# Will this change to a Trainium2 kernel pass its check?

The kernel runs 3 model parts in a row (loftr, wavlm, wan) on the 8 cores of one Trainium2 chip. It is written with Tile and Bass and kept as a source tree under src/, which a build step joins into one file. The check builds it, runs it in the instruction-level simulator with the race detector on, and compares the outputs with a reference. The source before the change passes.

## The change

~~~diff
--- a/src/common/consts.py
+++ b/src/common/consts.py
@@ -21,7 +21,6 @@
     ("vecs2", [128, 104], F32, "CK", 6848),
     ("rows2", [128, 128], BF16, "WF", 7680),
     ("eye", [128, 128], F32, "AC", 0),
-    ("zero", [128, 768], BF16, "WM", 9216),
     ("table", [128, TABLE - 128], F32, "AC", 20864),
 ]
 def table_data():
--- a/src/common/root.py
+++ b/src/common/root.py
@@ -7,8 +7,7 @@
         src = zero[:, :].unsqueeze(1).to_broadcast([128, self.rows * 8 // 128, 768])
         lane.up(engine.dma_start(out=dst, in_=src), 16)
         lane.holds(self.all, zero)
-    def send(self, x, src, after):
-        x.after(after)
+    def send(self, x, src):
         x.direct([self.all[:, :, :]], lambda rank: [(self.all[rank, :, :], src[:, :])], lambda rank: [0], "root")
     def store(self, engine, out, first=0, rows=None):
         rows = rows or self.rows
--- a/src/loftr/front.py
+++ b/src/loftr/front.py
@@ -16,7 +16,7 @@
     s.at["percore"] = s.load(k["percore"][:, :], ins["percore"][bass.ds(me * 128, 128), :], k["percore"])
     for name in ("k", "v", "q"):
         s.tiles(("l", name), t["l_w" + name], ins["loftr_w_" + name])
-        if name == "k":
+        if name == "q":
             s.at["table"] = s.load(k["table"][:, :], ins["table"][:, 128:], k["table"])
     for lane, vectors in ((s.rows, (("g_a", 0), ("b_a", 6))), (s.small, (("g_m", 12), ("b_m", 18)))):
         for name, row in vectors:
--- a/src/loftr/layer.py
+++ b/src/loftr/layer.py
@@ -8,7 +8,6 @@
 def opening(h, s, k, t, ins):
     nc = h.nc
     with h.section("loftr_front", [*s.ring, s.small, s.rows]):
-        nc.gpsimd.memset(k["zero"][:, :], 0.0)
         nc.gpsimd.memset(t["l_qa"][:, :, :], 0.0)
         nc.gpsimd.memset(t["l_qb"][:, :, :], 0.0)
         nc.gpsimd.memset(t["l_sm"][:, :, 80:128], 0.0)
@@ -39,7 +38,7 @@
         h.dve.holds(*_names(t, "xT", "c", "sq", "rs", "n", "h", "kT", "e1", "v1", "send"), *used)
         h.dve.holds(*(k[n] for n in ("ident", "ones", "vecs")))
         h.act.holds(*_names(t, "c", "sq", "e1", "v1", "knat", "send", "n", "h"), k["vecs"], *used)
-        h.pool.holds(*_names(t, "qa", "qb", "sm"), *(k[n] for n in ("flip", "swap", "causal", "pick80", "pick64", "earlier", "every", "percore", "cols", "table", "eye", "zero")))
+        h.pool.holds(*_names(t, "qa", "qb", "sm"), *(k[n] for n in ("flip", "swap", "causal", "pick80", "pick64", "earlier", "every", "percore", "cols", "table", "eye")))
 def queries(h, k, t):
     with h.section("loftr_queries"):
         front.queries(h, k, t)
--- a/src/schedule.py
+++ b/src/schedule.py
@@ -33,12 +33,10 @@
     ins["percore"] = nc.inline_tensor(consts.per_core_data().reshape(8 * 128, consts.PER_CORE), name="percore_in")[:, :]
     y0, y1 = Rows(nc, "y0_all", NA + NB, BF16), Rows(nc, "y1_all", NA, BF16)
     loftr.opening(h, s, k, l, ins)
-    with s.block(h, "stream_loftr", small=[s.late, s.bias]):
+    with s.block(h, "stream_loftr", small=[s.late]):
         wan_loads.mem_rows(s, n, ins)
         wan_loads.cross_columns(s, n, ins)
         wan_loads.bias_rows(s.late, nc.sync, n, ins)
-        for rows in (y0, y1):
-            rows.clear(s.bias, nc.sync, k["zero"])
     wavlm.zeros(h, k, w)
     x.scatter((l["l_got"][:, :], l["l_send"][:, :]), pattern=ROWS)
     with s.block(h, "stream_loftr_o", gate=l["l_got"]):
@@ -83,7 +81,6 @@
         wan_loads.mod_columns(h, s, n, ins, 1)
     wavlm.feed_forward(h, k, w)
     x.scatter(*((flat(w[f"w_parts{c}"]), flat(w[f"w_part{c}"])) for c in range(2)))
-    y0.send(x, l["l_ynat"], w["w_parts1"][:, :, :, :])
     wan.rope_tables(h, k, n)
     wan.fold(h, n, range(3, 6))
     wan.keep_warm(h, k, 8)
@@ -117,10 +114,14 @@
     with s.block(h, "stream_last", gate=n["n_recv"]):
         wan_loads.square(s, n, ins, "co", range(0, 4))
     wan.token_stages(h, k, n, w)
-    with s.block(h, "stream_ffn"):
+    with s.block(h, "stream_ffn", small=[s.bias]):
         wan_loads.feed_forward(s, n, ins)
+        for rows in (y0, y1):
+            rows.clear(s.bias, nc.sync, n["n_zero"])
     x.gather(*((flat(n[f"n_hg{c}"]), flat3(n[f"n_h3{c}"])) for c in range(4)))
-    y1.send(x, w["w_ynat"], n["n_hg3"][:, :, :, :])
+    x.after(n["n_hg3"][:, :, :, :])
+    y0.send(x, l["l_ynat"])
+    y1.send(x, w["w_ynat"])
     gate = nc.sync.keepalive_nop([nc.sync.lower_ap(n["n_hg3"][:, :, :, :])])
     with tc.issue_after(gate.ins):
         y0.store(nc.sync, outs[0][0 : 8 * NA, :], 0, NA)
--- a/src/wan/layer.py
+++ b/src/wan/layer.py
@@ -88,8 +88,9 @@
         h.dve.holds(*_names(t, "rk", "rq", "rot", "p", "neg", "tot", "pT", "send", "bslot"), k["percore"], *h.bank)
 def zeros(h, t):
     with h.section("wan_zeros"):
+        h.nc.gpsimd.memset(t["n_zero"][:, :], 0.0)
         h.pool.up(h.nc.gpsimd.memset(t["n_q2p"][:, :, 1:3, :], 0.0))
-        h.pool.holds(t["n_q2p"])
+        h.pool.holds(t["n_q2p"], t["n_zero"])
 def token_stages(h, k, t, w):
     with h.section("wan_tokens"):
         x2b = tokens.output(h, k, t, w["w_y"][:, :, :])
--- a/src/wan/plan.py
+++ b/src/wan/plan.py
@@ -70,6 +70,7 @@
     ("n_rs", [128, 64], F32, "AC", 22528),
     ("n_hid", [112, 5, 512], BF16, "WM", 18432),
     ("n_y", [128, 12, 64], BF16, "AC", 0),
+    ("n_zero", [128, 768], BF16, "AC", 33472),
     ("n_ynat0", [64, 768], BF16, "AC", 3072),
     ("n_ynat1", [64, 768], BF16, "AC", 4608),
     ("n_yall0", [64, 8, 768], BF16, "WM", 0),
~~~

## Review

The change moves the clearing of y0 and y1 from the stream_loftr block to stream_ffn, with a new zero tile n_zero at AC 33472, and moves y0.send behind n_hg3. This read is to show what the schedule orders around those places.

~~~text
$ cat -n src/schedule.py | sed -n '1,80p'
1	from src.common import consts
2	from src.common.arena import Arena, BF16
3	from src.common.exchange import ROWS, Exchange
4	from src.common.lanes import Hands, Lane
5	from src.common.root import Rows
6	from src.common.stream import Stream
7	from src.loftr import front as loftr_front
8	from src.loftr import layer as loftr
9	from src.loftr import plan as loftr_plan
10	from src.loftr.config import NA, NB
11	from src.wan import layer as wan
12	from src.wan import loads as wan_loads
13	from src.wan import plan as wan_plan
14	from src.wavlm import layer as wavlm
15	from src.wavlm import plan as wavlm_plan
16	from src.wavlm import qkv as wavlm_loads
17	from src.wavlm.exchange import window
18	def flat(t, pattern="p a b c -> p a (b c)"):
19	    return t[:, :, :, :].rearrange(pattern)
20	def flat3(t):
21	    return t[:, :, :].rearrange("p a b -> p (a b)")
22	def run(tc, ins, outs):
23	    nc = tc.nc
24	    arena = Arena(nc)
25	    h = Hands(tc)
26	    s = Stream(tc)
27	    x = Exchange(tc)
28	    s.small, s.rows, s.late, s.bias = (Lane(tc, None, n) for n in ("small", "rows", "late", "bias"))
29	    k = arena.plan(consts.ROWS)
30	    l, w, n = arena.plan(loftr_plan.ROWS), arena.plan(wavlm_plan.ROWS), arena.plan(wan_plan.ROWS)
31	    ins = {name: v[:] for name, v in ins.items()}
32	    ins["table"] = nc.inline_tensor(consts.table_data(), name="table_in")[:, :]
33	    ins["percore"] = nc.inline_tensor(consts.per_core_data().reshape(8 * 128, consts.PER_CORE), name="percore_in")[:, :]
34	    y0, y1 = Rows(nc, "y0_all", NA + NB, BF16), Rows(nc, "y1_all", NA, BF16)
35	    loftr.opening(h, s, k, l, ins)
36	    with s.block(h, "stream_loftr", small=[s.late, s.bias]):
37	        wan_loads.mem_rows(s, n, ins)
38	        wan_loads.cross_columns(s, n, ins)
39	        wan_loads.bias_rows(s.late, nc.sync, n, ins)
40	        for rows in (y0, y1):
41	            rows.clear(s.bias, nc.sync, k["zero"])
42	    wavlm.zeros(h, k, w)
43	    x.scatter((l["l_got"][:, :], l["l_send"][:, :]), pattern=ROWS)
44	    with s.block(h, "stream_loftr_o", gate=l["l_got"]):
45	        loftr_front.later_loads(s, l, ins, ("o",))
46	    loftr.queries(h, k, l)
47	    loftr.prefix(h, k, l)
48	    x.scatter((l["l_pab"][:, :], l["l_pre"][:, :]), pattern=ROWS)
49	    loftr.inside(h, k, l)
50	    wan.mem_columns(h, k, n)
51	    with s.block(h, "stream_wavlm", gate=l["l_pab"], small=[s.late, s.bias]):
52	        loftr_front.later_loads(s, l, ins, ("mup", "mdown"))
53	        wavlm_loads.bias_loads(s.bias, nc.sync, w, ins)
54	        wavlm_loads.loads(s, w, ins, ("k", "v", "q"))
55	        wavlm_loads.small_loads(h, s.late, nc.sync, k, w, ins)
56	        wan_loads.vector_rows(h, s.late, nc.sync, k["rows2"], ins)
57	    loftr.closing(h, k, l, n)
58	    loftr.feed_forward(h, k, l)
59	    wavlm.project(h, s, k, w, l["l_y"], l["l_y"][:, :, 0:NA])
60	    window(x, w)
61	    loftr.rows_out(h, k, l)
62	    wan.keep_warm(h, k, 16)
63	    with s.block(h, "stream_raw", gate=w["w_vn"], small=[s.late]):
64	        wavlm_loads.loads(s, w, ins, ("o",))
65	        wan_loads.mod_columns(h, s, n, ins, 0)
66	        wavlm_loads.ffn_loads(s, w, ins)
67	        wan_loads.slot_columns(h, s, n, ins)
68	        wan_loads.late_small(h, s.late, nc.sync, n, ins)
69	    wavlm.attention(h, k, w)
70	    wavlm.vector_table(h, k, w)
71	    wan.cond(h, k, n)
72	    wan.modulation(h, k, n, 0)
73	    x.gather((n["n_modg0"][:, :].rearrange("p (r c) -> p r c", r=8), n["n_msend0"][:, :]))
74	    wavlm.close_attention(h, k, w, l["l_y"], l["l_y"][:, :, 0:NA])
75	    x.gather(*((flat(w[f"w_xg{c}"]), flat3(w[f"w_nb{c}"])) for c in range(2)))
76	    wan.spread(h, k, n)
77	    wan.fold(h, n, range(0, 3))
78	    wan.keep_warm(h, k, 14)
79	    x.after(w["w_xg1"][:, :, :, :])
80	    x.gather((n["n_kv2g"][:, :, :, :, :].rearrange("p r t a c -> p r (t a c)"), flat3(n["n_kvs2"][:, :, :, :].rearrange("p t a c -> p t (a c)"))),
~~~

Those lines show the clear used lane s.bias in stream_loftr, and the blocks that name s.bias are stream_loftr and stream_wavlm. This read is to show the rest of the schedule: where wan.zeros, stream_ffn and the two stores stand.

~~~text
$ cat -n src/schedule.py | sed -n '80,145p'
80	    x.gather((n["n_kv2g"][:, :, :, :, :].rearrange("p r t a c -> p r (t a c)"), flat3(n["n_kvs2"][:, :, :, :].rearrange("p t a c -> p t (a c)"))),
81	             stream="quiet")
82	    with s.block(h, "stream_mod", gate=w["w_xg1"]):
83	        wan_loads.mod_columns(h, s, n, ins, 1)
84	    wavlm.feed_forward(h, k, w)
85	    x.scatter(*((flat(w[f"w_parts{c}"]), flat(w[f"w_part{c}"])) for c in range(2)))
86	    y0.send(x, l["l_ynat"], w["w_parts1"][:, :, :, :])
87	    wan.rope_tables(h, k, n)
88	    wan.fold(h, n, range(3, 6))
89	    wan.keep_warm(h, k, 8)
90	    with s.block(h, "stream_cq3", gate=w["w_parts1"]):
91	        wan_loads.square(s, n, ins, "cq", range(3, 4))
92	        wan_loads.square(s, n, ins, "cq", range(0, 1))
93	    wavlm.finish(h, k, w)
94	    wan.input_norm(h, k, n, w)
95	    x.gather((flat(n["n_ng"]), flat3(n["n_wn"])))
96	    wan.modulation(h, k, n, 1)
97	    x.gather((n["n_modg1"][:, :].rearrange("p (r c) -> p r c", r=8), n["n_msend1"][:, :]))
98	    wan.normal_keys(h, k, n)
99	    x.settle("quiet")
100	    wan.turn_keys(h, k, n)
101	    wan.keep_warm(h, k, 4)
102	    with s.block(h, "stream_cq1", gate=n["n_ng"]):
103	        wan_loads.square(s, n, ins, "cq", range(1, 3))
104	        wan_loads.square(s, n, ins, "o", range(0, 2))
105	    wan.queries_keys(h, k, n)
106	    x.gather((n["n_sg"][:, :], n["n_srow"][:, :]), pattern="R p f -> S (R p) f")
107	    wan.values_rope(h, k, n)
108	    wan.keep_warm(h, k, 6, bank=5)
109	    with s.block(h, "stream_co", gate=n["n_sg"]):
110	        wan_loads.square(s, n, ins, "o", range(2, 4))
111	    wan.self_attention(h, k, n)
112	    x.scatter((flat(n["n_recv"]), flat(n["n_send"])))
113	    wan.keep_warm(h, k, 14)
114	    wan.spread_rest(h, n)
115	    wan.zeros(h, n)
116	    wavlm.rows_out(h, k, w)
117	    with s.block(h, "stream_last", gate=n["n_recv"]):
118	        wan_loads.square(s, n, ins, "co", range(0, 4))
119	    wan.token_stages(h, k, n, w)
120	    with s.block(h, "stream_ffn"):
121	        wan_loads.feed_forward(s, n, ins)
122	    x.gather(*((flat(n[f"n_hg{c}"]), flat3(n[f"n_h3{c}"])) for c in range(4)))
123	    y1.send(x, w["w_ynat"], n["n_hg3"][:, :, :, :])
124	    gate = nc.sync.keepalive_nop([nc.sync.lower_ap(n["n_hg3"][:, :, :, :])])
125	    with tc.issue_after(gate.ins):
126	        y0.store(nc.sync, outs[0][0 : 8 * NA, :], 0, NA)
127	        y0.store(nc.sync, outs[0][8 * NA :, :], NA, NB)
128	        y1.store(nc.sync, outs[1][:, :])
129	    wan.keep_warm(h, k, 12)
130	    x.settle_all()
131	    wan.feed_forward(h, k, n)
132	    x.scatter(*((flat(n[f"n_parts{c}"]), flat(n[f"n_part{c}"])) for c in range(4)))
133	    wan.finish(h, k, n)
134	    yall = [n[f"n_yall{b}"] for b in range(2)]
135	    x.direct([y[:, :, :] for y in yall], lambda rank: [(y[:, rank, :], n[f"n_ynat{b}"][:, :]) for b, y in enumerate(yall)],
136	             lambda rank: [0], "root")
137	    x.settle_all()
138	    for b, y in enumerate(yall):
139	        dst = outs[2][:, b * 768 : b * 768 + 768].rearrange("(r p) f -> p r f", p=NA)
140	        (nc.sync, nc.scalar)[b].dma_start(out=dst, in_=y[:, :, :])
~~~

The earlier lines did not show the exchange. This read is to show how src/common/exchange.py builds direct, gather and after, and which semaphores and tiles order a send against the clear of the destination.

~~~text
$ cat -n src/common/exchange.py | sed -n '1,80p'
1	from contextlib import ExitStack
2	from src.common.direct import send_all
3	ALL = [list(range(8))]
4	RING = 8
5	STREAMS = 3
6	GATHER, SCATTER, ROWS = "R p f -> S p R f", "R p S f -> S p R f", "R (S p) f -> S (R p) f"
7	class Exchange:
8	    def __init__(self, tc):
9	        self.tc, self.last, self.open, self.taken, self.turn = tc, None, {}, 0, 0
10	    def settle_all(self):
11	        for stream in list(self.open):
12	            self.settle(stream)
13	    def settle(self, stream):
14	        if stream in self.open:
15	            cc, slot, count, sources, _ = self.open.pop(stream)
16	            cc.wait_inc(slot, count, acquire_for_writing=sources, block_collective=True)
17	    def _take(self, slots, stream):
18	        self.settle(stream)
19	        self.taken += slots
20	        for other in [o for o, sends in self.open.items() if self.taken - sends[-1] > RING]:
21	            self.settle(other)
22	    def _sends(self, pairs, stream=None, **how):
23	        tc = self.tc
24	        if stream is None:
25	            stream = self.turn % STREAMS
26	            self.turn += 1
27	        with ExitStack() as stack:
28	            if self.last is not None:
29	                stack.enter_context(tc.issue_after(self.last))
30	            self._take(len(pairs) + 1, stream)
31	            outs = [dst for dst, _ in pairs]
32	            cc = stack.enter_context(tc.collective(replica_groups=ALL, shared_outs=outs, sems=len(pairs) + 1, stream=stream))
33	            *slots, sent = cc.sems
34	            incs = [
35	                cc.remote_dma_broadcast_einops(dst, src, remote_sem=got, local_sem=sent, **how)
36	                for got, (dst, src) in zip(slots, pairs)
37	            ]
38	            for got, inc, (dst, _) in zip(slots, incs, pairs):
39	                cc.wait_inc(got, inc, acquire=[dst])
40	            own = tc.nc.gpsimd.remote_dma_broadcast_local_sem_inc * len(pairs)
41	            self.open[stream] = (cc, sent, own, [src for _, src in pairs], self.taken - len(pairs) - 1)
42	            self.last = cc.last_trigger.ins
43	    def gather(self, *pairs, pattern=GATHER, stream=None):
44	        self._sends(pairs, stream=stream, repeat=pattern)
45	    def scatter(self, *pairs, pattern=SCATTER):
46	        self._sends(pairs, rearrange=pattern)
47	    def after(self, arrived):
48	        pool = self.tc.nc.gpsimd
49	        with self.tc.issue_after(self.last):
50	            gate = pool.keepalive_nop([pool.lower_ap(arrived)])
51	        self.last = gate.ins
52	    def direct(self, outs, parcels, targets, stream):
53	        tc = self.tc
54	        with ExitStack() as stack:
55	            if self.last is not None:
56	                stack.enter_context(tc.issue_after(self.last))
57	            self._take(len(outs) + 1, stream)
58	            cc = stack.enter_context(tc.collective(
59	                replica_groups=ALL, shared_outs=outs, sems=len(outs) + 1, stream=stream, alternate_barrier_sems=True))
60	            send_all(tc, cc, parcels, targets, outs)
~~~

The earlier lines did not show the lanes. This read is to show what up, holds and section in src/common/lanes.py count and which waits they place.

~~~text
$ cat -n src/common/lanes.py | sed -n '1,80p'
1	from contextlib import contextmanager
2	LN_EXP, GELU = "natural_log_exp_and_others", "gelu_apprx_tanh_and_others"
3	class Lane:
4	    def __init__(self, tc, engine, name):
5	        self.e, self.sem, self.n, self.held = engine, tc.alloc_semaphore(name), 0, []
6	    def up(self, ins, by=1):
7	        ins.then_inc(self.sem, by)
8	        self.n += by
9	        return self.n
10	    def then(self, ins):
11	        self.wait(self, self.up(ins))
12	        return self.n
13	    def wait(self, lane, count):
14	        if count:
15	            self.e.wait_ge(lane.sem, count)
16	    def holds(self, *tensors, at=None):
17	        self.held.append((at, [t[:] for t in tensors]))
18	class Hands:
19	    def __init__(self, tc):
20	        self.tc, self.nc = tc, tc.nc
21	        nc = tc.nc
22	        self.pe, self.act, self.dve, self.pool = (
23	            Lane(tc, e, n) for e, n in ((nc.tensor, "pe"), (nc.scalar, "act"), (nc.vector, "dve"), (nc.gpsimd, "pool"))
24	        )
25	        self.sp = Lane(tc, nc.sync, "sp")
26	        self.lanes = [self.pe, self.act, self.dve, self.pool, self.sp]
27	        self._me = {}
28	        self.bank = [nc.alloc_psum_tensor(f"bank{i}", [128, 512]) for i in range(8)]
29	    def me(self, engine):
30	        key = str(engine.engine)
31	        if key not in self._me:
32	            self._me[key] = engine.partition_id()
33	        return self._me[key]
34	    def table(self, name):
35	        self.nc.scalar.preload_act_table_set(name)
36	    @contextmanager
37	    def section(self, name, extra=()):
38	        done = {}
39	        lanes = [*self.lanes, *extra]
40	        for lane in lanes:
41	            lane.n, lane.held = 0, []
42	        with self.tc.tile_critical(name=name, done=done):
43	            yield
44	            for lane in lanes:
45	                assert lane.n or not lane.held, f"{name}: {lane.sem} holds tensors but never counts"
46	                if lane.n:
47	                    done[(lane.sem, lane.n)] = []
48	                for at, tensors in lane.held:
49	                    done.setdefault((lane.sem, at or lane.n), []).extend(tensors)
~~~

The reads showed the ordering parts of the exchange and the lanes. Hazards: l_ynat overwritten before a late y0.send; n_zero at AC 33472 sharing bytes; remote writes against the clear; two root directs back to back; settle order. This read asks for all rows of the wan plan, to find tiles over the bytes of l_ynat and over bytes 33472 to 35008.

~~~text
$ cat -n src/wan/plan.py | sed -n '1,80p'
1	from src.common.arena import BF16, F32
2	ROWS = [
3	    ("n_wmod0", [128, 12, 384], BF16, "W1", 36864),
4	    ("n_wmod1", [128, 12, 768], BF16, "W1", 46080),
5	    *((f"n_wo{q}", [128, 3, 1536], BF16, "W1", 9216 * q) for q in range(4)),
6	    *((f"n_wcq{q}", [128, 3, 1536], BF16, "W1", 36864 + 9216 * q) for q in range(4)),
7	    *((f"n_wco{q}", [128, 3, 1536], BF16, "W2", 9216 * q) for q in range(4)),
8	    ("n_wup", [128, 12, 560], BF16, "W1", 0),
9	    ("n_wdown", [112, 5, 1536], BF16, "W1", 13440),
10	    *((f"n_hg{c}", [128, 8, 3, 64], BF16, "W1", 36864 + 3072 * c) for c in range(4)),
11	    *((f"n_part{c}", [128, 8, 3, 64], BF16, "W1", 49152 + 3072 * c) for c in range(4)),
12	    *((f"n_parts{c}", [128, 8, 3, 64], BF16, "W1", 61440 + 3072 * c) for c in range(4)),
13	    ("n_raw", [128, 12, 3, 256], BF16, "W1", 0),
14	    ("n_wckv", [128, 12, 384], BF16, "WM", 18432),
15	    ("n_wf", [128, 6, 6, 128], BF16, "WF", 0),
16	    ("n_mem", [128, 2, 1536], BF16, "W2", 36864),
17	    ("n_memT", [128, 12, 256], BF16, "W2", 27648),
18	    ("n_junk", [128, 1536], BF16, "AC", 33472),
19	    ("n_junk32", [128, 2, 3, 128], F32, "W2", 30720),
20	    ("n_kvs2", [128, 2, 2, 192], BF16, "WM", 12288),
21	    ("n_kv2g", [128, 8, 2, 2, 192], BF16, "WM", 0),
22	    ("n_k2T", [128, 12, 256], BF16, "WM", 12288),
23	    ("n_modg0", [128, 24], F32, "CK", 15456),
24	    ("n_modg1", [128, 48], F32, "CK", 15552),
25	    ("n_mods", [128, 72], F32, "CK", 15744),
26	    ("n_sc", [128, 12], BF16, "CK", 16032),
27	    ("n_mod0", [128, 12], BF16, "CK", 16064),
28	    ("n_bslot", [128, 8], F32, "CK", 16096),
29	    ("n_btmp", [128, 6], F32, "CK", 16320),
30	    ("n_msend0", [128, 3], F32, "CK", 16160),
31	    ("n_msend1", [128, 6], F32, "CK", 16192),
32	    ("n_gg", [128, 12], F32, "CK", 16224),
33	    ("n_r2", [128, 2], F32, "CK", 16288),
34	    ("n_bias", [12, 4, 128], BF16, "CK", 7264),
35	    ("n_bckv", [1, 384], BF16, "CK", 5152),
36	    ("n_wn", [128, 6, 64], BF16, "AC", 29888),
37	    ("n_ng", [128, 8, 6, 64], BF16, "W2", 18432),
38	    ("n_csn", [128, 12, 64], BF16, "W1", 64512),
39	    ("n_dup", [128, 12, 128], BF16, "W2", 24576),
40	    ("n_cs", [128, 2, 768], BF16, "WM", 24576),
41	    ("n_kq", [128, 1792], BF16, "AC", 0),
42	    ("n_rot", [128, 1792], BF16, "AC", 3584),
43	    ("n_sqr", [128, 2, 512], BF16, "AC", 7168),
44	    ("n_t1", [128, 2, 512], BF16, "AC", 9216),
45	    ("n_t2", [128, 2, 512], BF16, "AC", 33472),
46	    ("n_rk", [128, 512], F32, "AC", 11264),
47	    ("n_p", [128, 3, 512], BF16, "AC", 13312),
48	    ("n_v", [128, 4, 256], BF16, "AC", 16384),
49	    ("n_pT", [128, 4, 768], BF16, "WM", 18432),
50	    ("n_srow", [1, 1024], BF16, "AC", 25280),
51	    ("n_sg", [8, 1024], BF16, "AC", 31424),
52	    ("n_neg", [128, 6], F32, "AC", 23296),
53	    ("n_tot", [128, 6], F32, "AC", 23328),
54	    ("n_rq", [128, 6], F32, "AC", 23360),
55	    ("n_send", [128, 8, 2, 64], BF16, "AC", 18432),
56	    ("n_recv", [128, 8, 2, 64], BF16, "AC", 20480),
57	    ("n_mixB", [128, 4, 64], BF16, "AC", 22784),
58	    ("n_x2", [128, 12, 64], F32, "W2", 36864),
59	    ("n_x2b", [128, 12, 64], BF16, "W2", 39936),
60	    ("n_x3", [128, 12, 64], F32, "W2", 41472),
61	    ("n_x3b", [128, 12, 64], BF16, "W2", 44544),
62	    ("n_q2p", [128, 6, 4, 64], BF16, "AC", 0),
63	    ("n_p2", [128, 6, 256], BF16, "AC", 3072),
64	    ("n_pT2", [128, 12, 128], BF16, "AC", 6144),
65	    ("n_cmix", [128, 12, 64], BF16, "AC", 9216),
66	    ("n_c", [128, 12, 64], F32, "AC", 10752),
67	    ("n_sq", [128, 12, 64], BF16, "AC", 13824),
68	    ("n_n", [128, 12, 64], BF16, "AC", 15360),
69	    *((f"n_h3{c}", [128, 3, 64], BF16, "AC", 16896 + 384 * c) for c in range(4)),
70	    ("n_rs", [128, 64], F32, "AC", 22528),
71	    ("n_hid", [112, 5, 512], BF16, "WM", 18432),
72	    ("n_y", [128, 12, 64], BF16, "AC", 0),
73	    ("n_ynat0", [64, 768], BF16, "AC", 3072),
74	    ("n_ynat1", [64, 768], BF16, "AC", 4608),
75	    ("n_yall0", [64, 8, 768], BF16, "WM", 0),
76	    ("n_yall1", [64, 8, 768], BF16, "AC", 6144),
77	]
~~~

The earlier lines did not show the wavlm rows. This read asks which wavlm tiles cover the bytes of l_ynat and bytes 33472 to 35008 of AC.

~~~text
$ cat -n src/wavlm/plan.py | sed -n '1,60p'
1	from src.common.arena import BF16, F32
2	ROWS = [
3	    ("w_wk", [128, 6, 768], BF16, "W2", 0),
4	    ("w_wv", [128, 6, 768], BF16, "W2", 9216),
5	    ("w_wq", [128, 6, 768], BF16, "W2", 18432),
6	    ("w_wo", [128, 6, 768], BF16, "W2", 27648),
7	    ("w_wup", [128, 6, 384], BF16, "W2", 36864),
8	    ("w_wdown", [128, 3, 768], BF16, "W2", 41472),
9	    ("w_bias", [6, 5, 128], BF16, "CK", 10336),
10	    ("w_bv", [1, 768], BF16, "CK", 11616),
11	    ("w_mixT", [128, 6, 64], BF16, "CK", 13152),
12	    ("w_vs", [64, 768], BF16, "CK", 13920),
13	    ("w_pos", [128, 6, 256], BF16, "WF", 0),
14	    ("w_qbd", [128, 6, 2, 64], BF16, "WF", 3072),
15	    ("w_vn", [128, 2, 768], BF16, "WF", 4608),
16	    ("w_kg", [128, 4, 6, 64], BF16, "AC", 12288),
17	    ("w_ks", [128, 6, 64], BF16, "AC", 18432),
18	    ("w_neg", [128, 6], F32, "AC", 19200),
19	    ("w_sum", [128, 6], F32, "AC", 19232),
20	    ("w_x1", [128, 6, 64], F32, "AC", 19456),
21	    ("w_x1b", [128, 6, 64], BF16, "AC", 20992),
22	    ("w_rs", [128, 64], F32, "AC", 21760),
23	    ("w_sq", [128, 6, 64], BF16, "AC", 22016),
24	    ("w_p", [128, 6, 256], BF16, "AC", 25280),
25	    ("w_pT", [128, 12, 128], BF16, "AC", 28352),
26	    ("w_c", [128, 6, 64], F32, "AC", 31424),
27	    ("w_n", [128, 6, 64], F32, "AC", 32960),
28	    *((f"w_nb{c}", [128, 3, 64], BF16, "AC", 34496 + 384 * c) for c in range(2)),
29	    ("w_hid", [128, 3, 512], BF16, "AC", 35264),
30	    *((f"w_xg{c}", [128, 8, 3, 64], BF16, "W2", 3072 * c) for c in range(2)),
31	    *((f"w_part{c}", [128, 8, 3, 64], BF16, "W2", 6144 + 3072 * c) for c in range(2)),
32	    *((f"w_parts{c}", [128, 8, 3, 64], BF16, "W2", 12288 + 3072 * c) for c in range(2)),
33	    ("w_x2", [128, 6, 64], F32, "AC", 25280),
34	    ("w_x2b", [128, 6, 64], BF16, "AC", 26816),
35	    ("w_y", [128, 6, 64], BF16, "AC", 27584),
36	    ("w_ynat", [64, 768], BF16, "AC", 28352),
37	]
~~~

This read asks which loftr tiles lie in AC, and where l_ynat is placed among them.

~~~text
$ cat -n src/loftr/plan.py | sed -n '1,60p'
1	from src.common.arena import BF16, F32
2	ROWS = [
3	    ("l_wk", [128, 6, 768], BF16, "W1", 0),
4	    ("l_wv", [128, 6, 768], BF16, "W1", 9216),
5	    ("l_wq", [128, 6, 768], BF16, "W1", 18432),
6	    ("l_wo", [128, 6, 768], BF16, "W1", 27648),
7	    ("l_wup", [128, 6, 1536], BF16, "W1", 36864),
8	    ("l_wdown", [128, 12, 768], BF16, "W1", 55296),
9	    ("l_bias", [12, 5, 128], BF16, "CK", 7264),
10	    ("l_bv", [1, 768], BF16, "CK", 8544),
11	    ("l_vrows", [128, 128], BF16, "CK", 10080),
12	    ("l_xrow", [80, 768], BF16, "AC", 1856),
13	    ("l_xT", [128, 6, 80], BF16, "AC", 3392),
14	    ("l_c", [128, 6, 80], F32, "AC", 4352),
15	    ("l_sq", [128, 6, 80], BF16, "AC", 6272),
16	    ("l_rs", [128, 80], F32, "AC", 7232),
17	    ("l_n", [128, 6, 80], BF16, "AC", 7552),
18	    ("l_h", [128, 6, 80], BF16, "AC", 8512),
19	    ("l_kT", [128, 6, 80], BF16, "AC", 9472),
20	    ("l_e1", [128, 480], F32, "AC", 10432),
21	    ("l_e2", [128, 480], F32, "AC", 12352),
22	    ("l_qa", [128, 12, 128], BF16, "WM", 0),
23	    ("l_qb", [128, 12, 128], BF16, "WM", 3072),
24	    ("l_v1", [80, 12, 65], BF16, "AC", 16192),
25	    ("l_knat", [80, 768], BF16, "AC", 17760),
26	    ("l_send", [128, 780], BF16, "AC", 19296),
27	    ("l_got", [128, 780], BF16, "AC", 26496),
28	    ("l_pre", [128, 780], BF16, "AC", 28064),
29	    ("l_pab", [128, 780], BF16, "AC", 29632),
30	    ("l_sm", [80, 12, 128], BF16, "WM", 6144),
31	    ("l_x1", [128, 6, 80], F32, "AC", 36864),
32	    ("l_mix", [80, 768], BF16, "AC", 10432),
33	    ("l_mixT", [128, 6, 80], BF16, "AC", 12352),
34	    ("l_x1b", [128, 6, 80], BF16, "AC", 17760),
35	    ("l_hid", [128, 12, 80], BF16, "AC", 20864),
36	    ("l_y", [128, 6, 80], BF16, "AC", 22784),
37	    ("l_ynat", [80, 768], BF16, "AC", 23744),
38	]
~~~

The earlier lines showed the section wan_zeros and the name n_junk. This read asks which sections of src/wan/layer.py hold n_junk and n_t2.

~~~text
$ cat -n src/wan/layer.py | sed -n '1,80p'
1	from src.common import ffn
2	from src.common.lanes import GELU
3	from src.common.warm import warm
4	from src.wan import close, crosskv, mod, qkv, rope, selfatt, tokens
5	from src.wan.config import B_UP, KA, KB, KT, QA, QB, UP_ROWS, UP_TILES
6	def _names(t, *ns):
7	    return [t["n_" + n] for n in ns]
8	def cond(h, k, t):
9	    with h.section("wan_cond"):
10	        mod.silu(h, k, t)
11	        h.act.holds(t["n_mods"], k["vecs2"])
12	        h.dve.holds(*_names(t, "sc", "mods"), k["vecs2"])
13	def modulation(h, k, t, part):
14	    with h.section(f"wan_mod{part}"):
15	        mod.columns(h, k, t, h.bank[7], part)
16	        h.pe.holds(*_names(t, f"wmod{part}", "sc"), h.bank[7])
17	        h.dve.holds(t[f"n_msend{part}"], k["vecs2"], h.bank[7])
18	def keep_warm(h, k, count, bank=7):
19	    with h.section("warm"):
20	        warm(h, k, h.bank[bank], count)
21	        h.pe.holds(k["ident"], h.bank[bank])
22	def mem_columns(h, k, t):
23	    with h.section("wan_mem"):
24	        crosskv.turn_mem(h, k, t, h.bank[0:3])
25	        h.pe.holds(*_names(t, "mem", "memT"), k["ident"], *h.bank[0:3])
26	        h.act.holds(t["n_memT"], h.bank[1])
27	        h.dve.holds(t["n_memT"], h.bank[0], h.bank[2])
28	def normal_keys(h, k, t):
29	    with h.section("wan_normal_keys"):
30	        crosskv.normal_keys(h, k, t)
31	        h.act.holds(*_names(t, "kv2g", "junk", "r2"))
32	        h.dve.holds(*_names(t, "kv2g", "r2"))
33	def turn_keys(h, k, t):
34	    with h.section("wan_turn_keys"):
35	        crosskv.turn_keys(h, k, t, h.bank[0:3])
36	        h.pe.holds(t["n_kv2g"], k["ident"], *h.bank[0:3])
37	        h.act.holds(*_names(t, "gg", "k2T"), h.bank[1])
38	        h.dve.holds(*_names(t, "gg", "k2T"), k["vecs2"], h.bank[0], h.bank[2])
39	def spread(h, k, t):
40	    with h.section("wan_spread"):
41	        mod.slot_bias(h, k, t, h.bank[5], mod.spread(h, t, 0))
42	        h.pe.holds(*_names(t, "raw", "mod0"), h.bank[5])
43	        h.dve.holds(*_names(t, "mod0", "modg0", "mods", "bslot", "btmp"), k["vecs2"], k["percore"], h.bank[5])
44	def spread_rest(h, t):
45	    with h.section("wan_spread_rest"):
46	        mod.spread(h, t, 1)
47	        h.dve.holds(*_names(t, "modg1", "mods"))
48	def fold(h, t, rows):
49	    with h.section("wan_fold"):
50	        mod.fold(h, t, rows)
51	        h.act.holds(*_names(t, "raw", "mods", "junk32"))
52	        h.dve.holds(*_names(t, "raw", "mods", "wf", "junk32"))
53	def rope_tables(h, k, t):
54	    with h.section("wan_tables"):
55	        rope.tables(h, k, t, h.bank[4:6])
56	        h.pe.holds(t["n_dup"], k["ident"], *h.bank[4:6])
57	        h.act.holds(t["n_cs"], h.bank[5])
58	        h.dve.holds(*_names(t, "csn", "dup", "cs"), h.bank[4])
59	def input_norm(h, k, t, w):
60	    with h.section("wan_input"):
61	        close.input_norm(h, k, t, w, lambda i: None)
62	        h.pe.holds(w["w_y"], w["w_sq"], k["ones"], *h.bank[6:8])
63	        h.act.holds(w["w_c"], w["w_sq"], w["w_rs"], h.bank[7])
64	        h.dve.holds(w["w_y"], w["w_c"], w["w_rs"], t["n_wn"], *h.bank[6:8])
65	def queries_keys(h, k, t):
66	    with h.section("wan_qk"):
67	        qkv.project(h, k, t)
68	        h.pe.holds(*_names(t, "ng", "wf", "sqr"), k["cols"], *h.bank[0:6])
69	        h.act.holds(*_names(t, "sqr", "bslot"), *h.bank[0:6])
70	        h.dve.holds(*_names(t, "kq", "bslot"), k["vecs2"], *h.bank[0:6])
71	def values_rope(h, k, t):
72	    with h.section("wan_rope"):
73	        done = []
74	        for i, slot in enumerate((KA, KB, QA, QB)):
75	            done.append(rope.rotate(
76	                h, k, t, at=qkv.AT[slot], n=qkv.WIDTH[slot], bank=h.bank[i], buffer=i % 2, free=done[i - 2] if i > 1 else 0,
77	                table=512 if slot == QB else 0))
78	        qkv.values(h, t)
79	        h.pe.holds(*_names(t, "ng", "wf", "kq"), k["swap"], *h.bank[0:4], *h.bank[6:8])
80	        h.act.holds(t["n_v"], *h.bank[6:8])
~~~

The earlier lines did not show the rest of src/wan/layer.py. This read asks for the sections from wan_zeros to the finish, with the tiles that each one holds.

~~~text
$ cat -n src/wan/layer.py | sed -n '80,140p'
80	        h.act.holds(t["n_v"], *h.bank[6:8])
81	        h.dve.holds(*_names(t, "v", "kq", "cs", "t1", "t2", "rot"), *h.bank[0:4], *h.bank[6:8])
82	def self_attention(h, k, t):
83	    with h.section("wan_selfatt"):
84	        keys, rq = selfatt.scales(h, k, t)
85	        selfatt.attention(h, k, t, keys, rq)
86	        h.pe.holds(*_names(t, "sg", "rot", "p", "v", "pT"), k["ones"], k["ident"], *h.bank)
87	        h.act.holds(*_names(t, "rk", "rq", "p", "neg", "tot", "pT", "send", "bslot"), *h.bank)
88	        h.dve.holds(*_names(t, "rk", "rq", "rot", "p", "neg", "tot", "pT", "send", "bslot"), k["percore"], *h.bank)
89	def zeros(h, t):
90	    with h.section("wan_zeros"):
91	        h.pool.up(h.nc.gpsimd.memset(t["n_q2p"][:, :, 1:3, :], 0.0))
92	        h.pool.holds(t["n_q2p"])
93	def token_stages(h, k, t, w):
94	    with h.section("wan_tokens"):
95	        x2b = tokens.output(h, k, t, w["w_y"][:, :, :])
96	        q = tokens.queries(h, k, t, x2b)
97	        cmix = tokens.cross(h, k, t, q)
98	        x3b = tokens.cross_output(h, k, t, cmix)
99	        tokens.second_norm(h, k, t, x3b)
100	        h.table(GELU)
101	        h.pe.holds(*_names(t, "mixB", "bias", "x2b", "sq", "q2p", "k2T", "p2", "pT2", "kv2g", "cmix", "wco0", "wco1", "wco2", "wco3", "x3b"))
102	        h.pe.holds(k["pick64"], k["ones"], k["ident"], *h.bank)
103	        h.act.holds(*_names(t, "x2", "x2b", "sq", "rs", "p2", "neg", "tot", "pT2", "cmix", "x3", "x3b", "c", "n", "mods"), *h.bank)
104	        h.dve.holds(*_names(t, "mixB", "x2", "mods", "q2p", "rs", "neg", "tot", "p2", "pT2", "cmix", "x3", "c", "n"), w["w_y"], *h.bank)
105	def feed_forward(h, k, t):
106	    with h.section("wan_ffn"):
107	        bias = k["vecs2"][:, B_UP : B_UP + 5]
108	        x = _names(t, *(f"hg{c}" for c in range(4)))
109	        have = ffn.up(h, x=x, w=t["n_wup"], bias=bias, hid=t["n_hid"], tiles=UP_TILES, rows=UP_ROWS, banks=h.bank)
110	        h.pool.wait(h.act, have[0])
111	        for b in range(2):
112	            ins = h.nc.gpsimd.memset(t[f"n_yall{b}"][:, :, :], 0.0)
113	        h.pool.up(ins)
114	        h.pool.holds(*_names(t, "yall0", "yall1"))
115	        part = _names(t, *(f"part{c}" for c in range(4)))
116	        ffn.down(h, hid=t["n_hid"], w=t["n_wdown"], part=part, tiles=UP_TILES, rows=UP_ROWS, banks=h.bank, have=have, reuse=UP_TILES)
117	        h.pe.holds(*x, *_names(t, "wup", "wdown", "hid"), *h.bank)
118	        h.act.holds(t["n_hid"], k["vecs2"], *h.bank)
119	        h.dve.holds(*h.bank)
120	def finish(h, k, t):
121	    with h.section("wan_finish"):
122	        close.finish(h, k, t)
123	        h.pe.holds(*_names(t, "parts0", "parts1", "parts2", "parts3", "bias", "y"), k["pick64"], k["ident"], *h.bank[0:4])
124	        h.act.holds(*_names(t, "x2", "y"), *h.bank[0:4])
125	        h.dve.holds(*_names(t, "x2", "x3", "mods"), *h.bank[0:4])
~~~

The plan rows showed no printed tile over AC 23744 to 25280 besides l_ynat, and n_t2, n_junk, w_n and w_nb over n_zero. Open: two root directs now follow each other. Where does the library define alternate_barrier_sems and collective streams?

~~~text
$ grep -rnE 'alternate_barrier_sems|def collective|block_collective|class .*Collective|def wait_entry_barrier|def issue_after' lib/concourse
(library or docs, not printed)
~~~

The search pointed to lib/concourse/tile.py lines 603 to 806. This read asks which rule the class states for collectives of one stream and for its two barrier sets.

~~~text
$ cat -n lib/concourse/tile.py | sed -n '603,682p'
(library or docs, not printed)
~~~

The library lines 611 to 627 say that, without an entry, successive collectives with the same groups, stream and alternate_barrier_sems share one token. Open: w_n at AC 32960 also covers n_zero. This read asks who holds w_n in the wavlm sections.

~~~text
$ cat -n src/wavlm/layer.py | sed -n '1,62p'
1	from src.common import ffn, vectors
2	from src.common.lanes import GELU, LN_EXP
3	from src.wan.config import ROWS_USED
4	from src.wavlm import attend, close, qkv
5	from src.wavlm.config import B_UP, FF_TILES, KT
6	def _names(t, *names):
7	    return [t["w_" + n] for n in names]
8	def project(h, s, k, t, src, view):
9	    with h.section("wavlm_qkv"):
10	        qkv.project(h, s, k, t, view)
11	        h.pe.holds(src, *_names(t, "wk", "wv", "wq", "bias", "bv"), k["pick64"], k["ones"], *h.bank[2:6])
12	        h.act.holds(t["w_qbd"], *h.bank[2:6])
13	        h.dve.holds(t["w_qbd"], *h.bank[2:6])
14	def vector_table(h, k, t):
15	    with h.section("vectors"):
16	        vectors.turn(h, k["vecs2"], k["rows2"], 0, ROWS_USED, k["ident"], h.bank[7])
17	        h.pe.holds(k["rows2"], k["ident"], h.bank[7])
18	        h.dve.holds(k["vecs2"], h.bank[7])
19	def zeros(h, k, t):
20	    with h.section("wavlm_zeros"):
21	        h.nc.gpsimd.memset(k["rows2"][:, :], 0.0)
22	        h.pool.up(h.nc.gpsimd.memset(t["w_qbd"][:, :, :, :], 0.0))
23	        h.pool.holds(t["w_qbd"], k["rows2"])
24	def attention(h, k, t):
25	    with h.section("wavlm_attend"):
26	        attend.window_attention(h, k, t)
27	        h.pe.holds(*_names(t, "kg", "qbd", "pos", "p", "vn", "pT"), k["ident"], k["flip"], *h.bank[0:5], h.bank[7])
28	        h.act.holds(*_names(t, "p", "pT", "neg", "sum", "mixT"), *h.bank[0:5])
29	        h.dve.holds(*_names(t, "p", "pT", "neg", "sum", "mixT"), *h.bank[0:5])
30	def close_attention(h, k, t, src, view):
31	    with h.section("wavlm_close"):
32	        used = [h.bank[2], *h.bank[6:8]]
33	        close.project(h, k, t, view)
34	        h.table(GELU)
35	        h.pe.holds(*_names(t, "mixT", "wo", "bias", "x1b", "sq"), k["pick64"], k["ones"], k["ident"], *used)
36	        h.act.holds(*_names(t, "x1", "x1b", "c", "sq", "rs", "n"), k["vecs2"], *used)
37	        h.dve.holds(*_names(t, "x1", "c", "rs", "n"), src, k["vecs2"], *used)
38	def feed_forward(h, k, t):
39	    with h.section("wavlm_ffn"):
40	        bias = k["vecs2"][:, B_UP : B_UP + FF_TILES]
41	        x = _names(t, "xg0", "xg1")
42	        have = ffn.up(h, x=x, w=t["w_wup"], bias=bias, hid=t["w_hid"], tiles=FF_TILES, rows=128, banks=h.bank)
43	        h.table(LN_EXP)
44	        ffn.down(h, hid=t["w_hid"], w=t["w_wdown"], part=_names(t, "part0", "part1"), tiles=FF_TILES, rows=128, banks=h.bank, have=have, reuse=FF_TILES)
45	        h.pe.holds(*x, *_names(t, "wup", "wdown", "hid"), *h.bank)
46	        h.act.holds(t["w_hid"], k["vecs2"], *h.bank)
47	        h.dve.holds(*h.bank)
48	def finish(h, k, t):
49	    with h.section("wavlm_finish"):
50	        used = [h.bank[2], *h.bank[6:8]]
51	        close.finish(h, k, t)
52	        h.pe.holds(*_names(t, "parts0", "parts1", "bias", "x2b", "sq"), k["pick64"], k["ident"], k["ones"], *used)
53	        h.dve.holds(*_names(t, "x2", "n", "c", "rs", "y"), k["vecs2"], *used)
54	        h.act.holds(*_names(t, "x2", "x2b", "c", "sq", "rs", "y"), k["vecs2"], *used)
55	def rows_out(h, k, t):
56	    with h.section("wavlm_rows"):
57	        close.token_major(h, k, t)
58	        h.pe.holds(t["w_y"], k["ident"], h.bank[3])
59	        h.act.holds(t["w_ynat"], h.bank[3])
~~~

The wavlm lines 53 and 36 hold w_n on vector and scalar. Whether one count covers both memsets of wan_zeros stays open, weighed as low.

## Verdict

1. The change clears y0 and y1 in stream_ffn from n_zero, sends y0 after n_hg3, and loads the table after q.
2. y0's source: l_ynat covers AC 23744 to 25280 (80 rows of 768 BF16, 1536 bytes a partition). The plans show n_rq ending at 23384 and n_srow and w_p starting at 25280; nothing printed overlaps, so the late source survives.
3. n_zero covers AC 33472 to 35008, shared with n_junk, n_t2, w_n and w_nb. n_junk, n_t2 and w_n are held in their sections. w_nb's sends settle before n_junk is written.
4. Clear against remote writes: both DMAs raise s.bias, 32 in all, holding the Rows tensor and n_zero. The lane's count restarts at section entry.
5. Two root sends in a row: both go through direct with the same groups, stream and alternate_barrier_sems and no entry; by tile.py 611 to 627 they share a token, and the later ready signal waits for the arrivals announced so far on the earlier one's slots, save those it settled.
6. Settles: without y0's 2 slots, w_nb settles at the n_ng gather, n_kvs2 at n_modg1, w_part at n_sg; n_junk, n_k2T and n_wco0 come later.
7. Open: one count for both memsets in wan_zeros; wavlm zeros does the same, which closes nothing. It likely holds. The l_ynat lifetime weighs most and comes out clean.

Forecast: passes.

## The check

~~~text
tile_stack_loftr_wavlm_wan.py: 40 modules, 2079 lines
Relative error of output 0 in the simulator: 3.018e-03
Relative error of output 1 in the simulator: 8.437e-03
Relative error of output 2 in the simulator: 8.076e-03
1 passed
~~~

## What the pass rests on

The check passed with output 0 at 3.018e-03, so the late y0.send found l_ynat intact. Its placement at AC 23744 carries the change. Where does the library test that a read finds bytes last written through its tensor?

~~~text
$ grep -rnE 'potentially conflicting|def .*(check|assert).*(uninit|written|conflict)' lib/concourse
(library or docs, not printed)
~~~

The placement question also needs the writer of l_ynat. This read asks what src/loftr/close.py reads and writes in the copy at line 48, so that a moved l_ynat would harm the late send and not that copy.

~~~text
$ cat -n src/loftr/close.py | sed -n '30,50p'
30	        done = pe.up(matmul.weight_cols(nc, bank, t["l_wup"], t["l_h"], range(KT), 6, N, first=part * 6))
31	        act.wait(pe, done)
32	        hid.append(act.up(nc.scalar.activation(
33	            t["l_hid"][:, part * 6 : part * 6 + 6, :], bank[:, 0:480].rearrange("p (k n) -> p k n", n=N), ACT.Gelu_apprx_tanh)))
34	    matmul.bias_cols(nc, h.bank[0][:, 0:480], t["l_bias"][0:6, 3, :], k["pick80"], 6, N)
35	    for part in range(2):
36	        pe.wait(act, hid[part])
37	        ins = matmul.weight_cols(nc, h.bank[0], t["l_wdown"], t["l_hid"], range(6 * part, 6 * part + 6), 6, N, last=part == 1)
38	    done = pe.up(ins)
39	    dve.wait(pe, done)
40	    return dve.up(nc.vector.tensor_tensor(
41	        t["l_y"][:, :, :], h.bank[0][:, 0:480].rearrange("p (k n) -> p k n", n=N), t["l_x1"][:, :, :], ALU.add))
42	def token_major(h, k, t):
43	    nc, pe, act = h.nc, h.pe, h.act
44	    view = h.bank[1][0:N, 0:384].bitcast(BF16)
45	    for i in range(KT):
46	        ins = nc.tensor.transpose(view[:, i * 128 : (i + 1) * 128], t["l_y"][:, i, :], k["ident"][:, :])
47	    act.wait(pe, pe.up(ins))
48	    return act.up(nc.scalar.copy(t["l_ynat"][:, :], view))
~~~

The plan rows showed eye, n_kq, n_q2p and n_y at AC 0. This search asks which lines over src write or read n_kq, n_q2p, n_y or eye, so that the last writer of those bytes ahead of the late send is known.

~~~text
$ grep -rnE '"n_kq"|"n_q2p"|"n_y"|"eye"|, eye' src
src/wan/tokens.py:64:        out = t["n_q2p"][:, 3 * b : 3 * b + 3, 0:4:3, :]
src/wan/tokens.py:74:                out, lhsT=t["n_q2p"][:, pair, 2 * hh : 2 * hh + 2, :], rhs=t["n_k2T"][:, 2 * pair + hh, :],
src/wan/layer.py:92:        h.pool.up(h.nc.gpsimd.memset(t["n_q2p"][:, :, 1:3, :], 0.0))
src/wan/layer.py:93:        h.pool.holds(t["n_q2p"], t["n_zero"])
src/wan/close.py:21:        pe.wait(act, act.up(nc.scalar.copy(t["n_y"][:, cols, :], t["n_x2"][:, cols, :])))
src/wan/close.py:24:            ins = nc.tensor.transpose(view[:, i * 128 : i * 128 + 128], t["n_y"][:, 6 * b + i, :], k["ident"][:, :])
src/wan/rope.py:19:    x = t["n_kq"][:, at : at + n]
src/wan/plan.py:41:    ("n_kq", [128, 1792], BF16, "AC", 0),
src/wan/plan.py:62:    ("n_q2p", [128, 6, 4, 64], BF16, "AC", 0),
src/wan/plan.py:72:    ("n_y", [128, 12, 64], BF16, "AC", 0),
src/wan/qkv.py:42:            t["n_kq"][:, AT[slot] : AT[slot] + n], out, t["n_bslot"][:, slot : slot + 1],
src/common/consts.py:23:    ("eye", [128, 128], F32, "AC", 0),
src/common/consts.py:49:def first(h, k, eye):
src/common/consts.py:52:    return ones, h.dve.up(h.nc.vector.tensor_copy(k["ident"][:, :], k["eye"][:, :]))
src/common/consts.py:54:    e, eye = h.nc.gpsimd, k["eye"]
src/common/consts.py:56:        return h.pool.up(e.tensor_copy(k[name][:, :, :], eye[0:12, 0:12].unsqueeze(2).to_broadcast([12, 12, n])))
src/loftr/layer.py:17:        ones, ident = consts.first(h, k, s.at["eye"])
src/loftr/layer.py:22:        h.pool.wait(*s.at["eye"])
src/loftr/layer.py:41:        h.pool.holds(*_names(t, "qa", "qb", "sm"), *(k[n] for n in ("flip", "swap", "causal", "pick80", "pick64", "earlier", "every", "percore", "cols", "table", "eye")))
src/loftr/front.py:15:    s.at["eye"] = s.load(k["eye"][:, :], ins["table"][:, 0:128], k["eye"])
~~~

The last search showed n_kq and n_q2p at AC 0, written in src/wan/qkv.py line 42, src/wan/layer.py line 92 and src/wan/tokens.py line 64, and eye read in the opening. Does the late y0.send still find its rows when l_ynat lies at AC 0?

The late y0.send in src/schedule.py is safe because l_ynat sits at AC 23744, bytes that no printed later tile covers, from its copy in src/loftr/close.py line 48 to the send. At AC 0 the copy is likely still sound, but n_kq and n_q2p are written over its rows before the send, which now stands behind n_hg3. At its old place, behind w_parts1, the send would come before those writes. So the kernel should fail with a bad read of l_ynat.

~~~diff
--- a/src/loftr/plan.py
+++ b/src/loftr/plan.py
@@ -34,6 +34,6 @@
     ("l_x1b", [128, 6, 80], BF16, "AC", 17760),
     ("l_hid", [128, 12, 80], BF16, "AC", 20864),
     ("l_y", [128, 6, 80], BF16, "AC", 22784),
-    ("l_ynat", [80, 768], BF16, "AC", 23744),
+    ("l_ynat", [80, 768], BF16, "AC", 0),
 ]
 
~~~

The build likely succeeds. In the simulator the remote send of y0 reads l_ynat where n_q2p was written last, so the run should stop with a bad read, "potentially conflicting with" naming n_q2p.

~~~text
tile_stack_loftr_wavlm_wan.py: 40 modules, 2079 lines
E   concourse.bass_interp.WorkerFailure: Worker process crashed during simulation: 1 (exit code 1), 5 (exit code 1), 8 (exit code 1)
E   Worker 1 raised RuntimeError: Attempt to read data for sbuf tensor timed_kernel/l_ynat_144 (id: 57) accessed memory that's potentially conflicting with
E     - timed_kernel/n_q2p_260 (debug: Some(OpDebugInfo(OpDebugInfoData { op_name: None, tensorizer_id: None, filename: Some("tile_stack_loftr_wavlm_wan.py"), lineno: Some(25), bass_funcname: Some("common_arena__Arena.place"), kernel_name: Some("test_tile_stack_loftr_wavlm_wan:timed_kernel"), 
E    [len(self.mem_ids) = 191]
E   caused by RuntimeError: in instruction I-4837: OpDebugInfo(OpDebugInfoData { op_name: None, tensorizer_id: None, filename: Some("tile_stack_loftr_wavlm_wan.py"), lineno: Some(49), bass_funcname: Some("common_direct__send_all"), kernel_name: Some("test_tile_stack_loftr_wavlm_wan:timed_kernel"), 
E   (The other workers' errors are in this exception's `raised`, and on stderr.)
1 failed
~~~

## Why

The changed kernel passes with y0.send in src/schedule.py behind the gate on n_hg3, so l_ynat, copied in src/loftr/close.py line 48, has to keep its rows through the token stages. In src/loftr/plan.py it starts at AC 23744 and ends at 25280, where n_srow and w_p begin; n_q2p lies at AC 0. With only l_ynat moved to AC 0, the run stopped in send_all, whose read of l_ynat met bytes potentially conflicting with n_q2p. That bears out the placement; the runs do not isolate the count on s.bias, the n_zero tile, the settles or the table load, and the old send position was not run with l_ynat at AC 0. In these runs, y0.send held with l_ynat apart from n_q2p, and the late send failed once the two shared bytes.

Read before the verdict: src/schedule.py:1-80, src/schedule.py:80-145, src/common/exchange.py:1-80, src/common/lanes.py:1-80, src/wan/plan.py:1-80, src/wavlm/plan.py:1-60, src/loftr/plan.py:1-60, src/wan/layer.py:1-80, src/wan/layer.py:80-140, lib/concourse/tile.py:603-682, src/wavlm/layer.py:1-62.
